# Will this change to a Trainium2 kernel pass its check?

The kernel runs 3 model parts in a row (aimv2, helium, llama1b) on the 8 cores of one Trainium2 chip. It is written with Tile and Bass and kept as a source tree under src/, which a build step joins into one file. The check builds it, runs it in the instruction-level simulator with the race detector on, and compares the outputs with a reference. The source before the change passes.

## The change

~~~diff
--- a/src/aimv2/attend.py
+++ b/src/aimv2/attend.py
@@ -22,6 +22,6 @@
     pT, v, out = arena("a.pT", t), arena("a.v"), arena("a.mix", t)
     bank = arena.bank(MIX, [P, P], F32)
     accumulate(kit, bank[:], [(v[:, j, :], pT[:, j, :]) for j in range(TILES)])
-    copy_out(kit, out[:], bank[:], "act")
+    kit.last_message = copy_out(kit, out[:], bank[:], "act")
     kit.exchange.send(arena("a.mix_all", t)[:], out[:], SPREAD)
 
--- a/src/aimv2/ffn.py
+++ b/src/aimv2/ffn.py
@@ -46,6 +46,6 @@
         pairs = [(hidT[: rows_of(f), f, :], arena("a.w_d", f)[: rows_of(f), cols(half, D // 2)]) for f in range(KH)]
         full = bank[:].rearrange("p (r c) -> p r c", c=P)
         jobs.append(Job(bank, bank[:], pairs).to(engine, partial(copy_out, kit, out, full, engine), part))
-    kit.pipelines.run("down", jobs)
+    kit.last_message = kit.pipelines.run("down", jobs)
     kit.exchange.send(arena("a.part_all", t)[:], part[:], SCATTER)
 
--- a/src/aimv2/fold.py
+++ b/src/aimv2/fold.py
@@ -8,7 +8,7 @@
     parts, msg = arena("a.part_all", t), arena("a.y_msg", t)
     bank = arena.bank(FOLD, [P, P], F32)
     accumulate(kit, bank[:], [(parts[:, r, :], kit.const.eye[:]) for r in range(CORES)])
-    kit.nc.vector.tensor_tensor(msg[:], bank[:], arena("a.x1", t)[:], ALU.add)
+    kit.last_message = kit.nc.vector.tensor_tensor(msg[:], bank[:], arena("a.x1", t)[:], ALU.add)
     kit.exchange.send(arena("a.y_all", t)[:], msg[:], SPREAD)
     if t:
         kit.nc.scalar.activation(arena("a.sq_y", t)[:], msg[:], ACT.Square)
--- a/src/aimv2/outproj.py
+++ b/src/aimv2/outproj.py
@@ -3,21 +3,18 @@
 from src.common.columns import column
 from src.common.dims import ACT, F32, P
 from src.common.exchange import SPREAD
-from src.common.pipeline import Job
+from src.common.matmul import accumulate
 from src.common.message import send_squares
 from src.common.transpose import copy_out
 def project(kit, t):
     arena = kit.arena
     mix, w, msg = arena("a.mix_all", t), arena("a.w_o"), arena("a.x1_msg", t)
     bank = arena.bank(OUT, [P, P], F32)
-    pairs = [(arena("a.xr")[:, t, :], kit.const.eye[:])]
-    job = Job(bank, bank[:], pairs + [(w[:, k, :], mix[:, k, :]) for k in range(KD)])
-    sq, x1, scalar = arena("a.sq", t), arena("a.x1", t), kit.nc.scalar
-    job.to("act", lambda: scalar.activation(msg[:], bank[:], ACT.Copy, scale=column(kit, "aimv2_g_m")), msg, arena("g.columns1"))
-    job.to("act", lambda: scalar.activation(sq[:], bank[:], ACT.Square), sq)
-    job.to("dve", lambda: copy_out(kit, x1[:], bank[:], "dve"), x1)
-    kit.pipelines.run("project", [job])
+    accumulate(kit, bank[:], [(arena("a.xr")[:, t, :], kit.const.eye[:])] + [(w[:, k, :], mix[:, k, :]) for k in range(KD)])
+    kit.last_message = kit.nc.scalar.activation(msg[:], bank[:], ACT.Copy, scale=column(kit, "aimv2_g_m"))
     kit.exchange.send(arena("a.x1_all", t)[:], msg[:], SPREAD)
+    kit.nc.scalar.activation(arena("a.sq", t)[:], bank[:], ACT.Square)
+    copy_out(kit, arena("a.x1", t)[:], bank[:], "dve")
 def sums(kit, t):
     send_squares(kit, kit.arena("a.sq", t), kit.arena("a.sums", t), kit.arena("a.x1_sums", t), SUMS)
 
--- a/src/aimv2/plan.py
+++ b/src/aimv2/plan.py
@@ -10,7 +10,7 @@
     Buffer("a.part_all", (CORES, P), BF16, START, "a.fold", TILES),
     Buffer("a.y_all", (KD, P), BF16, START, END, TILES),
     Buffer("a.y_sums", (2 * P,), BF16, START, END, TILES, rows=CORES),
-    Buffer("f.parts", (CORES, COLUMNS), BF16, START, "f.sum_x1 f.sum_y l.gather", 3, shared=True),
+    Buffer("f.parts", (CORES, COLUMNS), BF16, START, "f.sum_x1 f.sum_y", 2, shared=True),
 ]
 BUFFERS = RECEIVED + [
     Buffer("a.x", (KD * P,), BF16, START, "a.scale f.sum_x1", TILES),
@@ -52,7 +52,7 @@
     Buffer("f.pT", (TILES, LEAD), BF16, "f.turn_p", "f.mix"),
     Buffer("f.inv", (LEAD,), F32, "f.mix", "f.mix"),
     Buffer("f.mix", (LEAD,), BF16, "f.mix", "f.project"),
-    Buffer("f.msg", (COLUMNS,), BF16, "f.project f.down h.first.project", END, 3, shared=True),
+    Buffer("f.msg", (COLUMNS,), BF16, "f.project f.down", END, 2, shared=True),
     Buffer("f.sq", (KD, LEAD), BF16, "f.sum_x1", "h.first.root"),
     Buffer("f.xg", (KD, LEAD), BF16, "f.sum_x1", "f.up f.gate"),
     Buffer("f.x1", (KD * LEAD,), F32, "f.sum_x1", "f.sum_y"),
@@ -65,10 +65,10 @@
     Buffer("f.hid", (KH, LEAD), BF16, "f.activate", "f.down"),
     Buffer("f.y", (KD, LEAD), BF16, "f.sum_y", "l.gather"),
 ]
-IN, QK, V = (0, 1, 2, 5), (3, 4), (5, 2)
-SCORE, PT, MIX = (6, 7), (0, 1), (5, 2)
-OUT, SUMS = (0,), (1,)
-GATE, UP, HIDT, DOWN = (3, 4), (5,), (1,), (0, 1)
-FOLD, ROWS = (1,), (6, 7)
-F_PARTS, F_SUM, F_ROOT, F_GATE, F_UP, F_DOWN = (3, 4), (6,), (7,), (3,), (4,), (6, 7)
+IN, QK, V = (0, 1, 2, 5), (3, 4, 6, 7), (0, 1)
+SCORE, PT, MIX = (2, 5), (6, 7), (3, 4)
+OUT, SUMS = (0,), (2,)
+GATE, UP, HIDT, DOWN = (3,), (4,), (0,), (0, 1)
+FOLD, ROWS = (2,), (6, 7)
+F_PARTS, F_SUM, F_ROOT, F_GATE, F_UP, F_DOWN = (0, 1), (6,), (7,), (3,), (4,), (6, 7)
 
--- a/src/chunks.py
+++ b/src/chunks.py
@@ -4,12 +4,11 @@
     ("a.output", 2),
     ("a.hidden", 7),
     ("h.projections", 9),
-    ("h.first", 2),
+    ("h.output", 4),
     ("l.projections", 6),
     ("l.keys", 4),
     ("l.values", 4),
     ("l.output", 4),
-    ("h.output", 4),
 )
 def loads(name):
     at = 0
--- a/src/common/columns.py
+++ b/src/common/columns.py
@@ -12,7 +12,7 @@
 BUFFERS += [Buffer(f"g.{name}.bf16", (m, 8), BF16, START, "g.turn") for name, m in SPREAD_GAINS.items()]
 BUFFERS += [Buffer(f"g.{name}", (m, 8), F32, "g.turn", END) for name, m in SPREAD_GAINS.items()]
 def load(kit, group):
-    rows, at, queue = kit.arena(f"g.rows{group}"), 0, kit.nc.sync
+    rows, at, queue = kit.arena(f"g.rows{group}"), 0, kit.nc.sync if group else kit.nc.gpsimd
     for name, n in GROUPS[group]:
         values = kit.ins[name]
         if len(values.shape) == 1:
--- a/src/common/consts.py
+++ b/src/common/consts.py
@@ -35,9 +35,8 @@
         self.mark(self.causal[:], [[-1, P]], 0, compare=ALU.is_ge, fill=MASKED)
         self.mark(self.select[:, :32].rearrange("p (i h) -> p i h", h=2), [[-2, 16], [0, 2]], -1)
         self.mark(self.select[:, 32:], [[-1, 32]], 0)
-        neighbours = self.swap[:].rearrange("p (i two) -> p i two", two=2)
-        self.mark(neighbours[:, :, 0], [[-2, 64]], -1, fill=-1.0)
-        self.mark(neighbours[:, :, 1], [[-2, 64]], 0)
+        self.mark(self.swap[:, :64], [[-1, 64]], -64, fill=-1.0)
+        self.mark(self.swap[:, 64:], [[-1, 64]], 0)
         self.mark(self.pairs[:64], [[-2, 8], [1, 16]], 0, step=0)
         self.mark(self.pairs[64:], [[-2, 8], [1, 16]], -1, step=0)
         halves = self.turn64[:].rearrange("p (b two i) -> p b two i", two=2, i=32)
--- a/src/common/exchange.py
+++ b/src/common/exchange.py
@@ -25,25 +25,26 @@
         self.completions += self.tc.nc.gpsimd.remote_dma_broadcast_local_sem_inc
     def send_home(self, dst, src, apart=False):
         slots = [self.free.pop(0) for _ in range(CORES)] if apart else [self.free.pop(0)] * CORES
-        each = HOME_ENGINES.bit_count()
+        each = HOME_ENGINES.bit_count() * len(src)
         for arm in self.tc.SwitchCoreId([mybir.EngineType.Pool], n=NODE):
             rank = arm.logical % CORES
             home = get_cc_xor_peer_info(arm.logical, rank)
-            self.cc.remote_dma(
-                dst[rank],
-                src,
-                remote_sem=slots[rank],
-                pid=home.peer_pid,
-                routing_id=home.peer_routing_id,
-                dma_engine_mask=HOME_ENGINES,
-                local_sem=self.done,
-            )
+            for to, piece in zip(dst[rank], src):
+                self.cc.remote_dma(
+                    to,
+                    piece,
+                    remote_sem=slots[rank],
+                    pid=home.peer_pid,
+                    routing_id=home.peer_routing_id,
+                    dma_engine_mask=HOME_ENGINES,
+                    local_sem=self.done,
+                )
             if rank == 0 and apart:
-                for one, part in zip(slots, dst):
-                    self.cc.wait_inc(one, each, acquire=[part])
+                for one, parts in zip(slots, dst):
+                    self.cc.wait_inc(one, each, acquire=parts)
             elif rank == 0:
-                self.cc.wait_inc(slots[0], CORES * each, acquire=dst)
-        self.sources.append(src)
+                self.cc.wait_inc(slots[0], CORES * each, acquire=[part for parts in dst for part in parts])
+        self.sources += src
         self.completions += each
     def finish(self):
         self.cc.wait_inc(self.done, self.completions, acquire_for_writing=self.sources, block_collective=True)
--- a/src/common/kit.py
+++ b/src/common/kit.py
@@ -13,5 +13,6 @@
     pipelines: object = None
     core: object = None
     last_matmul: object = None
+    last_message: object = None
     notes: dict = field(default_factory=dict)
 
--- a/src/common/parts.py
+++ b/src/common/parts.py
@@ -11,7 +11,7 @@
         for j in range(half):
             accumulate(kit, bank[:, j, :], blocks[i * half + j])
         out = msg[:, i * half * width : (i + 1) * half * width].rearrange("p (j t) -> p j t", t=width)
-        copy_out(kit, out, bank[:], engine)
+        kit.last_message = copy_out(kit, out, bank[:], engine)
     kit.exchange.send(arena("f.parts", which)[:], msg[:], GATHER)
 def add_parts(kit, which, bank, own=()):
     for i, (out, lhsT, rhs) in enumerate(own):
--- a/src/common/pipeline.py
+++ b/src/common/pipeline.py
@@ -35,4 +35,5 @@
                 if counts[e]:
                     done[sems[e], counts[e]] = list({ap.tensor.name: ap for ap in tiles[e]}.values())
         kit.last_matmul = section
+        return section
 
--- a/src/common/stream.py
+++ b/src/common/stream.py
@@ -1,5 +1,5 @@
 from src.common.order import wait_for
-RING = 12
+RING = 8
 class Stream:
     def __init__(self, kit, lists):
         self.kit, self.issued = kit, 0
@@ -15,8 +15,8 @@
             with tc.tile_critical(name=f"load{self.issued}", done=done) as section:
                 for out, in_ in chunk:
                     nc.sync.dma_start(out, in_).then_inc(landed, 16)
-            if gated and self.kit.last_matmul is not None:
-                wait_for(tc, section, self.kit.last_matmul)
+            if gated:
+                wait_for(tc, section, self.kit.last_message)
     def finish(self):
         assert next(self.chunks, None) is None, "the order leaves loads out"
 
--- a/src/helium/attend.py
+++ b/src/helium/attend.py
@@ -3,7 +3,7 @@
 from src.common.matmul import accumulate
 from src.common.softmax import exponents, normalise
 from src.common.transpose import copy_out, flip
-from src.helium.config import HEADS, SCALE
+from src.helium.config import E, HEADS, SCALE
 from src.helium.plan import MIX, PT, SCORE
 def scores(kit, i, h):
     arena, n = kit.arena, i + 1
@@ -19,12 +19,13 @@
     flip(kit, bank, [p[:, h, cols(j)] for j in range(n)])
     copy_out(kit, kit.arena("h.pT", i)[:, h, :n, :], bank[:], engine)
 def mix(kit, i):
-    arena, v, pT = kit.arena, kit.arena("h.v"), kit.arena("h.pT", i)
+    arena, pT = kit.arena, kit.arena("h.pT", i)
+    v = [arena("h.qkv", j)[:, (HEADS + 1) * E :] for j in range(i + 1)]
     bank = kit.notes["mix", i] = arena.bank(MIX, [P, HEADS, P], F32)
     for h in range(HEADS):
-        accumulate(kit, bank[:, h, :], [(v[:, j, :], pT[:, h, j, :]) for j in range(i + 1)])
+        accumulate(kit, bank[:, h, :], [(v[j], pT[:, h, j, :]) for j in range(i + 1)])
 def send_mix(kit, i):
     arena, out = kit.arena, kit.arena("h.mix", i)
-    copy_out(kit, out[:], kit.notes["mix", i][:], "act")
+    kit.last_message = copy_out(kit, out[:], kit.notes["mix", i][:], "act")
     kit.exchange.send(arena("h.mix_all", i)[:].rearrange("p r h t -> p r (h t)"), out[:].rearrange("p h t -> p (h t)"), GATHER)
 
--- a/src/helium/first.py
+++ b/src/helium/first.py
@@ -1,17 +1,17 @@
 from src.aimv2.config import LEAD
 from src.common.dims import ALU, F32, P
+from src.common.exchange import GATHER, SPREAD
 from src.common.matmul import accumulate
 from src.common.norm import diagonal, everywhere, root_of_slots
-from src.common.parts import send_parts
 from src.common.softmax import exponents
 from src.common.transpose import copy_out
-from src.helium.config import E, EPS, EVERY, FEW, HEADS, KD, ROOT, SCALE, Y
-from src.helium.plan import F_MIX, F_PARTS, F_QK, F_ROOT, F_SCALE, F_SCORE, F_SWAP, F_TABLES, F_V
+from src.helium.config import E, EPS, EVERY, FEW, HEADS, KD, KO, ROOT, SCALE, Y
+from src.helium.plan import F_MIX, F_OUT, F_QK, F_ROOT, F_SCALE, F_SCORE, F_SWAP, F_TABLES, F_V
 QUERIES = HEADS * FEW
 def tables(kit):
     arena, both = kit.arena, kit.arena("f.angles")
-    angles = arena("h.angles")[:LEAD, :, 0, :].unsqueeze(3).to_broadcast([LEAD, 2, E // 2, 2])
-    kit.nc.vector.tensor_copy(both[:].rearrange("t c (e two) -> t c e two", two=2), angles)
+    angles = arena("h.angles")[:LEAD, :, 0, :].unsqueeze(2).to_broadcast([LEAD, 2, 2, E // 2])
+    kit.nc.vector.tensor_copy(both[:].rearrange("t c (two e) -> t c two e", two=2), angles)
     bank = arena.bank(F_TABLES, [P, 2, QUERIES + LEAD], F32)
     for c in range(2):
         accumulate(kit, bank[:, c, :], [(both[:, c, :], kit.const.select[:])])
@@ -60,12 +60,16 @@
     for i, of in enumerate((kit.const.ones[:LEAD], arena("f.v")[:])):
         accumulate(kit, bank[:, i, :], [(of, pT[:])])
     nc.vector.reciprocal(inv[:], bank[:, 0, :])
-    nc.vector.tensor_tensor(arena("f.mix2")[:], bank[:, 1, :], inv[:], ALU.mult)
-def project(kit):
-    out, blocks = kit.arena("f.mix2"), []
+    kit.last_message = nc.vector.tensor_tensor(arena("f.mix2")[:], bank[:, 1, :], inv[:], ALU.mult)
+    kit.exchange.send(arena("f.few_all")[:], arena("f.mix2")[:], GATHER)
+def collect(kit):
+    arena, n = kit.arena, KO // 4
+    out, every = arena("f.out"), arena("f.few_all")
+    bank = arena.bank(F_OUT, [P, 2, FEW], F32)
     for m in range(2):
-        for k in range(KD):
-            columns = slice(m * Y + k, (m + 1) * Y, KD)
-            blocks.append([(kit.arena("f.h_w_o", h)[:, columns], out[:, h:QUERIES:HEADS]) for h in range(HEADS)])
-    send_parts(kit, 2, blocks, F_PARTS)
+        pairs = [(arena("h.w_o", k // n)[:, k % n, m, :], every[:, k // HEADS, k % HEADS :: HEADS]) for k in range(KO)]
+        accumulate(kit, bank[:, m, :], pairs)
+    kit.last_message = copy_out(kit, out[:], bank[:], "dve")
+    for m in range(2):
+        kit.exchange.send(arena("l.x_all", m)[:], out[:, m, :], SPREAD)
 
--- a/src/helium/fold.py
+++ b/src/helium/fold.py
@@ -15,5 +15,8 @@
         for name, pieces, at, n in PARTS:
             raw = kit.arena(name, k * pieces // KD)[:, m, k % (KD // pieces), :]
             accumulate(kit, bank[:, at : at + n], [(diagonal[:, m, k, :], raw)], first=m == 0 and at == 0, last=m == 1 and at + n == QKV)
-    copy_out(kit, kit.arena("h.w")[:, k, :], bank[:], engine)
+    w, n = kit.arena("h.w")[:, k, :], (HEADS + 1) * E
+    pairs = bank[:, :n].rearrange("p (h i two) -> p h two i", two=2, i=E // 2)
+    copy_out(kit, w[:, :n].rearrange("p (h two i) -> p h two i", two=2, i=E // 2), pairs, engine)
+    copy_out(kit, w[:, n:], bank[:, n:], engine)
 
--- a/src/helium/loads.py
+++ b/src/helium/loads.py
@@ -1,6 +1,6 @@
 import concourse.bass as bass
 from src.common.dims import P, cols
-from src.helium.config import HEADS, KD, KO, Y
+from src.helium.config import KD, KO, Y
 def halves(kit, buffer, name, pieces, slots):
     w = kit.ins[name][:, :].rearrange("(m p k) c -> p m (k c)", p=P, m=2)
     n = slots // pieces * kit.ins[name].shape[1]
@@ -12,9 +12,6 @@
         yield from halves(kit, buffer, name, pieces, KD)
     names = ("helium_cos", "helium_sin")
     yield [(kit.arena("h.angles")[:, i], kit.ins[n][:, :].rearrange("(t p) e -> p t e", p=P)) for i, n in enumerate(names)]
-def first_output(kit):
-    for h in range(HEADS):
-        yield [(kit.arena("f.h_w_o", h)[:], kit.ins["helium_w_o"][bass.ds(kit.core * HEADS * P + h * P, P), :])]
 def output(kit):
     w = [kit.ins["helium_w_o"][:, bass.ds(kit.core * P + half * Y, P)].rearrange("(k p) c -> p k c", p=P) for half in range(2)]
     for i in range(4):
--- a/src/helium/outproj.py
+++ b/src/helium/outproj.py
@@ -1,7 +1,7 @@
 from src.common.dims import CORES, F32, P
 from src.common.pipeline import Job
 from src.common.transpose import copy_out
-from src.helium.config import HEADS, KO, Y, source
+from src.helium.config import HEADS, KO, source
 from src.helium.plan import OUT
 def project(kit, i):
     arena = kit.arena
@@ -11,12 +11,10 @@
     pairs = [(arena("a.y_msg", source(i))[:], both)]
     pairs += [(mix[:, k // HEADS, k % HEADS, :], arena("h.w_o", k // n)[:, k % n, :, :]) for k in range(KO)]
     job = Job(bank, bank[:], pairs).to("act", lambda: copy_out(kit, y[:], bank[:], "act"), y)
-    kit.pipelines.run("project", [job])
+    kit.last_message = kit.pipelines.run("project", [job])
 def send(kit, i):
-    slots = [kit.arena("h.y_all", i)[:, r] for r in range(CORES)]
-    kit.exchange.send_home(slots, kit.arena("h.y", i)[:])
+    every, mine = kit.arena("h.y_all", i), kit.arena("h.y", i)
+    kit.exchange.send_home([[every[:, m, r, :] for m in range(2)] for r in range(CORES)], [mine[:, m, :] for m in range(2)])
 def write(kit, i):
-    for m in range(2):
-        rows = kit.outs[1][i * P : (i + 1) * P, m * Y : (m + 1) * Y].rearrange("p (r c) -> p r c", c=P)
-        kit.nc.sync.dma_start(rows, kit.arena("h.y_all", i)[:, :, m, :])
+    kit.nc.sync.dma_start(kit.outs[1][i * P : (i + 1) * P, :], kit.arena("h.y_all", i)[:].rearrange("p m r c -> p (m r c)"))
 
--- a/src/helium/plan.py
+++ b/src/helium/plan.py
@@ -2,10 +2,11 @@
 from src.common.arena import END, START, Buffer
 from src.common.dims import BF16, CORES, F32, P
 from src.aimv2.config import LEAD
-from src.helium.config import E, FEW, HEADS, KD, KO, QKV, TILES, Y
+from src.helium.config import E, FEW, HEADS, KD, KO, QKV, TILES
 RECEIVED = [
     Buffer("h.mix_all", (CORES, HEADS, P), BF16, START, "h.project", TILES),
-    Buffer("h.y_all", (CORES, 2, P), BF16, START, END, TILES),
+    Buffer("f.few_all", (CORES, HEADS * FEW), BF16, START, "h.first.collect"),
+    Buffer("h.y_all", (2, CORES, P), BF16, START, END, TILES),
 ]
 AT_HOME = ("h.y_all",)
 BUFFERS = RECEIVED + [
@@ -14,15 +15,14 @@
     Buffer("h.v_raw", (2, KD // 2, E), BF16, loads("h.projections"), "h.fold", 2, shared=True),
     Buffer("h.w", (KD, QKV), BF16, "h.fold", "h.multiply"),
     Buffer("h.diagonal", (2, KD, P), BF16, "h.diagonals", "h.fold"),
-    Buffer("h.w_o", (KO // 4, 2, P), BF16, loads("h.output"), "h.project", 4, shared=True),
+    Buffer("h.w_o", (KO // 4, 2, P), BF16, loads("h.output"), "h.project h.first.collect", 4, shared=True),
     Buffer("h.angles", (2, TILES, E // 2), BF16, START, "h.rotate"),
     Buffer("h.rms", (2,), F32, "h.root", "h.rotate", TILES),
-    Buffer("h.turn", (2, E // 2), F32, "h.rotate", "h.rotate", TILES),
-    Buffer("h.prod", (4, HEADS + 1, E // 2), F32, "h.rotate", "h.rotate", TILES),
+    Buffer("h.qkv", (QKV,), BF16, "h.rotate", "h.mix", TILES, shared=True),
+    Buffer("h.prod", (4, HEADS + 1, E // 2), BF16, "h.rotate", "h.rotate", TILES),
     Buffer("h.qk", (HEADS + 1, E), BF16, "h.rotate", "h.turn", TILES),
     Buffer("h.qT", (HEADS, P), BF16, "h.turn", "h.scores", TILES),
     Buffer("h.kT", (TILES, P), BF16, "h.turn", "h.scores"),
-    Buffer("h.v", (TILES, E), BF16, "h.rotate", "h.mix"),
     Buffer("h.soft", (HEADS, 4), F32, "h.scores", "h.norm", TILES),
     Buffer("h.p", (HEADS, TILES * P), BF16, "h.scores", "h.turn_p", TILES),
     Buffer("h.pT", (HEADS, TILES, P), BF16, "h.turn_p", "h.mix", TILES),
@@ -30,7 +30,6 @@
     Buffer("h.y", (2, P), BF16, "h.project", END, TILES),
 ]
 BUFFERS += [
-    Buffer("f.h_w_o", (2 * Y,), BF16, loads("h.first"), "h.first.project", HEADS, shared=True),
     Buffer("f.angles", (2, E), BF16, "h.first.tables", "h.first.tables", rows=LEAD),
     Buffer("f.tables", (2, HEADS * FEW + LEAD), F32, "h.first.tables", "h.first.swap"),
     Buffer("f.qk", (HEADS * FEW + LEAD,), BF16, "h.first.query_key", "h.first.swap"),
@@ -41,10 +40,11 @@
     Buffer("f.few", (LEAD,), BF16, "h.first.attend", "h.first.attend", rows=HEADS * FEW),
     Buffer("f.fewT", (HEADS * FEW,), BF16, "h.first.attend", "h.first.mix", rows=LEAD),
     Buffer("f.inv2", (HEADS * FEW,), F32, "h.first.mix", "h.first.mix"),
-    Buffer("f.mix2", (HEADS * FEW,), BF16, "h.first.mix", "h.first.project"),
+    Buffer("f.mix2", (HEADS * FEW,), BF16, "h.first.mix", END),
+    Buffer("f.out", (2, FEW), BF16, "h.first.collect", END),
 ]
-QKV_RING, TURN, SUMS = (3, 4), (5,), (1,)
-SCORE, PT, MIX = (0, 1), (5, 2), (5,)
-OUT, FOLD = (6, 7), (5, 2)
-F_QK, F_V, F_ROOT, F_SWAP, F_SCALE, F_SCORE, F_MIX, F_PARTS, F_TABLES = (7,), (2,), (6,), (6,), (7,), (6,), (7,), (6, 2), (2,)
+QKV_RING, TURN, SUMS = (3,), (5,), (2,)
+SCORE, PT, MIX = (0, 1), (4, 5), (4,)
+OUT, FOLD = (6, 7), (5,)
+F_QK, F_V, F_ROOT, F_SWAP, F_SCALE, F_SCORE, F_MIX, F_OUT, F_TABLES = (7,), (5,), (6,), (6,), (7,), (6,), (7,), (6,), (5,)
 
--- a/src/helium/qkv.py
+++ b/src/helium/qkv.py
@@ -13,16 +13,13 @@
     return accumulate(kit, bank[:], [(y[:, k, :], w[:, k, :]) for k in range(KD)])
 def rotate_heads(kit, i):
     arena, nc = kit.arena, kit.nc
-    rms, turn, bank = arena("h.rms", i), arena("h.turn", i), kit.notes["qkv", i]
-    root, scale = rms[:, 0:1], rms[:, 1:2]
-    nc.vector.tensor_scalar(scale, root, ROOT, None, ALU.mult)
-    nc.vector.tensor_scalar(turn[:], arena("h.angles")[:, :, i, :], scale, None, ALU.mult)
+    rms, qkv, prod, qk = arena("h.rms", i), arena("h.qkv", i), arena("h.prod", i), arena("h.qk", i)
+    nc.gpsimd.tensor_scalar(rms[:, 1:2], rms[:, 0:1], ROOT, None, ALU.mult)
+    nc.scalar.activation(qkv[:], kit.notes["qkv", i][:], ACT.Copy, scale=rms[:, 1:2])
     n = HEADS + 1
-    pairs = lambda ap: [ap.rearrange("p (h e two) -> p h e two", h=n, two=2)[:, :, :, c] for c in range(2)]
-    cos, sin = (turn[:, c : c + 1, :].to_broadcast([P, n, E // 2]) for c in range(2))
-    qk, prod = arena("h.qk", i), arena("h.prod", i)
-    rotate(kit, pairs(qk[:].rearrange("p h e -> p (h e)")), pairs(bank[:, : n * E]), cos, sin, [prod[:, c] for c in range(4)])
-    nc.scalar.activation(arena("h.v")[:, i, :], bank[:, n * E :], ACT.Copy, scale=scale)
+    halves = lambda ap: [ap.rearrange("p (h two e) -> p h two e", h=n, two=2)[:, :, c] for c in range(2)]
+    cos, sin = (arena("h.angles")[:, c, i : i + 1, :].to_broadcast([P, n, E // 2]) for c in range(2))
+    rotate(kit, halves(qk[:].rearrange("p h e -> p (h e)")), halves(qkv[:, : n * E]), cos, sin, [prod[:, c] for c in range(4)])
 def turn(kit, i):
     arena, n = kit.arena, HEADS + 1
     qk, out = arena("h.qk", i), arena.bank(TURN, [P, n, P], BF16)
--- a/src/llama1b/outproj.py
+++ b/src/llama1b/outproj.py
@@ -10,9 +10,9 @@
     for m in range(2):
         for k in range(SLOTS):
             accumulate(kit, bank[:, m * SLOTS + k, :], [(arena("l.w_o", g * 2 + m)[:, k::SLOTS], mixT[:, g, :]) for g in range(2)])
-    copy_out(kit, part[:], bank[:], "dve")
-    slots = [arena("l.part_all")[:, r, :] for r in range(CORES)]
-    kit.exchange.send_home(slots, part[:].rearrange("p c t -> p (c t)"), apart=True)
+    kit.last_message = copy_out(kit, part[:], bank[:], "dve")
+    slots = [[arena("l.part_all")[:, r, :]] for r in range(CORES)]
+    kit.exchange.send_home(slots, [part[:].rearrange("p c t -> p (c t)")], apart=True)
 def add_up(kit):
     arena = kit.arena
     parts, x, yT, y = arena("l.part_all"), arena("l.x"), arena("l.yT"), arena("l.y")
--- a/src/llama1b/plan.py
+++ b/src/llama1b/plan.py
@@ -3,6 +3,7 @@
 from src.common.dims import BF16, CORES, F32, P
 from src.llama1b.config import B, D, E, HEADS, KD, KEYS, PAIRS, PARTS, PAST, ROWS, SLOTS
 RECEIVED = [
+    Buffer("l.x_all", (SLOTS, B), BF16, START, "l.gather", 2, shared=True),
     Buffer("l.part_all", (CORES, KD * B), BF16, START, END),
 ]
 AT_HOME = ("l.part_all",)
@@ -36,8 +37,8 @@
     Buffer("l.yT", (2, SLOTS, B), BF16, "l.add_up", END),
     Buffer("l.y", (D,), BF16, "l.add_up", END, rows=B),
 ]
-CACHE = (0, 5)
-X, ROOT_RING, QKV, TURN, SPREAD = (7,), (6,), (2,), (7,), (6,)
-SCORE, NEW, PT, MIX = (7,), (2,), (6,), (7,)
-OUT, SUM, Y = (6,), (4,), (6, 7)
+CACHE = (2,)
+ROOT_RING, QKV, TURN, SPREAD = (6,), (7,), (6,), (7,)
+SCORE, NEW, PT, MIX = (6,), (7,), (6,), (7,)
+OUT, SUM, Y = (6,), (3,), (4, 5)
 
--- a/src/llama1b/qkv.py
+++ b/src/llama1b/qkv.py
@@ -2,19 +2,16 @@
 from src.common.dims import ACT, ALU, F32, P, cols
 from src.common.matmul import accumulate
 from src.common.norm import diagonal, everywhere, root_of_slots
-from src.common.parts import COLUMNS, add_parts
 from src.common.transpose import copy_out
 from src.helium.config import EVERY
 from src.llama1b.config import B, D, E, EPS, PARTS, ROOT, SLOTS
-from src.llama1b.plan import QKV, ROOT_RING, TURN, X
+from src.llama1b.plan import QKV, ROOT_RING, TURN
 PLACES = [(m, k) for m in range(2) for k in range(SLOTS)]
 def gather(kit):
     arena, nc = kit.arena, kit.nc
     x, sq, xg, g = arena("l.x"), arena("l.sq"), arena("l.xg"), arena("g.llama1b_g_a")
-    bank, y = arena.bank(X, [P, COLUMNS], F32), arena("f.y")[:, :, EVERY]
-    halves = bank[:].rearrange("p (m k t) -> p m k t", m=2, t=B)
-    add_parts(kit, 2, bank, [(halves[:, m], kit.const.eye[:], y) for m in range(2)])
-    copy_out(kit, x[:], halves, "dve")
+    for m in range(2):
+        nc.vector.tensor_tensor(x[:, m], arena("l.x_all", m)[:], arena("f.y")[:, :, EVERY], ALU.add)
     nc.scalar.activation(sq[:], x[:], ACT.Square)
     for m in range(2):
         nc.vector.tensor_tensor(xg[:, m], x[:, m], g[:, m, :].unsqueeze(2).to_broadcast([P, SLOTS, B]), ALU.mult)
--- a/src/order.py
+++ b/src/order.py
@@ -1,42 +1,28 @@
 ORDER = [
-    ("consts.first",), ("load", 4, False), ("columns", 0), ("load", 3, False), ("core",), ("load", 1, False),
-    ("columns", 1), ("load", 4, False), ("zero", 0), ("zero", 1), ("zero", 2), ("zero", 3), ("open",), ("warm", 9, 7),
-    ("g.turn", 0), ("a.squares", 0), ("a.squares", 1), ("a.squares", 2), ("a.squares", 3), ("warm", 2, 7),
-    ("a.root", 0), ("a.scale", 0), ("a.root", 1), ("a.scale", 1), ("a.turn", 0, 0, "dve"), ("a.root", 2),
-    ("a.scale", 2), ("a.turn", 0, 1, "dve"), ("warm", 2, 7), ("a.turn", 1, 1, "act"), ("a.root", 3), ("a.scale", 3),
-    ("a.turn", 1, 0, "dve"), ("a.residual",), ("warm", 1, 7), ("a.turn", 2, 1, "act"), ("a.turn", 2, 0, "dve"),
-    ("a.query_key", 1, 0, "act"), ("a.turn", 3, 1, "act"), ("a.turn", 3, 0, "dve"), ("a.query_key", 1, 1, "act"),
-    ("a.query_key", 0, 1, "act"), ("a.query_key", 1, 2, "act"), ("a.query_key", 1, 3, "act"),
-    ("a.values", 0, "act"), ("f.scores",), ("a.values", 1, "dve"), ("a.values", 2, "dve"), ("a.values", 3, "dve"),
-    ("f.turn_p",), ("a.query_key", 0, 2, "act"), ("f.mix",), ("a.scores", 1), ("f.project",), ("a.query_key", 0, 3, "act"),
-    ("load", 4), ("a.norm", 1), ("a.turn_p", 1, "dve"), ("a.scores", 2), ("a.mix", 1), ("a.query_key", 0, 0, "act"),
-    ("load", 3), ("a.norm", 2), ("a.turn_p", 2, "dve"), ("a.scores", 3), ("a.mix", 2), ("g.turn", 1), ("load", 2),
-    ("a.norm", 3), ("a.turn_p", 3, "act"), ("a.scores", 0), ("a.mix", 3), ("consts.rest",), ("load", 2), ("a.norm", 0),
-    ("a.turn_p", 0, "dve"), ("a.mix", 0), ("h.diagonals",), ("warm", 4, 0), ("load", 2),
-    ("f.sum_x1", 1), ("f.root",), ("f.gate",), ("f.scale",), ("f.up",), ("a.project", 1), ("f.activate",), ("f.down",),
-    ("a.sums_x1", 1), ("load", 2), ("a.project", 2), ("a.sums_x1", 2), ("h.fold", 0, "act"), ("a.project", 3),
-    ("a.sums_x1", 3), ("load", 2), ("h.fold", 1, "dve"), ("h.fold", 2, "act"), ("a.project", 0), ("a.sums_x1", 0),
-    ("load", 2), ("h.fold", 3, "dve"), ("h.fold", 4, "act"), ("h.fold", 5, "dve"), ("h.fold", 6, "act"), ("h.fold", 7, "dve"),
-    ("h.first.tables",),
-    ("a.root_x1", 1), ("f.sum_y",), ("h.first.query_key",), ("h.first.values",), ("h.first.root",), ("h.first.swap",),
-    ("a.gate", 1), ("h.first.scale",), ("h.first.rotate",), ("h.first.attend",), ("a.up", 1), ("a.activate", 1),
-    ("h.first.mix",), ("a.root_x1", 2), ("h.first.project",), ("a.finish", 1), ("load", 2), ("a.gate", 2), ("a.turn_hid", 1),
-    ("a.activate", 2), ("a.down", 1), ("a.up", 2), ("load", 2), ("a.finish", 2), ("a.root_x1", 3), ("a.gate", 3), ("a.turn_hid", 2),
-    ("a.activate", 3), ("a.down", 2), ("a.up", 3), ("load", 2), ("a.finish", 3), ("l.turn_keys", 0, "dve"), ("l.turn_keys", 1, "act"),
-    ("a.turn_hid", 3), ("a.down", 3), ("load", 2),
-    ("l.gather",), ("l.root",), ("l.multiply",), ("l.turn_keys", 2, "act"), ("l.scale",), ("l.turn_keys", 3, "dve"),
-    ("l.turn_keys", 4, "act"), ("a.fold", 1), ("a.sums_y", 1), ("l.turn_keys", 5, "dve"), ("l.rotate",), ("l.turn_keys", 6, "act"),
-    ("l.turn_keys", 7, "dve"), ("l.spread",), ("load", 3), ("a.fold", 2), ("a.sums_y", 2), ("l.score",), ("l.softmax",), ("load", 3),
-    ("a.root_x1", 0), ("a.gate", 0), ("a.fold", 3), ("a.sums_y", 3), ("a.activate", 0), ("load", 2),
-    ("l.turn",), ("l.own",), ("a.up", 0), ("a.finish", 0), ("h.root", 0), ("h.multiply", 0), ("l.mix",), ("load", 2), ("h.rotate", 0), ("a.turn_hid", 0),
-    ("l.project",), ("a.down", 0),
-    ("h.root", 1), ("h.multiply", 1), ("h.turn", 0), ("h.scores", 0, 0), ("h.scores", 0, 1), ("h.rotate", 1), ("h.norm", 0, 0),
-    ("h.norm", 0, 1), ("h.turn_p", 0, 0, "act"), ("h.turn_p", 0, 1, "dve"), ("h.root", 2), ("h.multiply", 2), ("h.turn", 1),
-    ("h.mix", 0), ("h.send_mix", 0), ("h.scores", 1, 0), ("h.scores", 1, 1), ("h.rotate", 2), ("h.norm", 1, 0), ("h.norm", 1, 1),
-    ("h.turn_p", 1, 0, "act"), ("h.turn_p", 1, 1, "dve"), ("h.turn", 2), ("h.mix", 1), ("h.send_mix", 1), ("h.scores", 2, 0),
-    ("h.scores", 2, 1), ("h.norm", 2, 0), ("h.norm", 2, 1), ("h.turn_p", 2, 0, "act"), ("h.turn_p", 2, 1, "dve"), ("h.mix", 2),
-    ("h.send_mix", 2), ("a.fold", 0), ("a.rows", 1, "act"), ("l.add_up",), ("h.project", 0), ("h.send", 0), ("a.rows", 2, "act"),
-    ("h.project", 1), ("h.send", 1), ("a.rows", 3, "act"), ("h.write", 0), ("h.project", 2), ("h.send", 2), ("a.rows", 0, "act"),
-    ("h.write", 1), ("h.write", 2),
+    ("consts.first",), ("columns", 0), ("load", 7, False), ("core",), ("load", 1, False), ("columns", 1), ("load", 5, False),
+    ("zero", 0, "act"), ("zero", 1, "dve"), ("zero", 2, "dve"), ("zero", 3, "dve"), ("open",), ("warm", 12, 7),
+    ("a.squares", 0), ("a.squares", 1), ("a.squares", 2), ("a.squares", 3), ("a.root", 0), ("g.turn", 0), ("warm", 3, 7),
+    ("a.scale", 0), ("a.root", 1), ("a.turn", 0, 0, "dve"), ("a.scale", 1), ("warm", 2, 7), ("a.root", 2), ("a.turn", 0, 1, "dve"),
+    ("a.scale", 2), ("a.turn", 1, 1, "act"), ("a.root", 3), ("a.turn", 1, 0, "dve"), ("a.residual",), ("warm", 1, 7),
+    ("a.scale", 3), ("a.query_key", 1, 0, "dve"), ("a.turn", 2, 1, "act"), ("a.turn", 2, 0, "dve"), ("a.query_key", 1, 1, "dve"),
+    ("a.turn", 3, 1, "act"), ("a.turn", 3, 0, "dve"), ("a.query_key", 0, 1, "dve"), ("a.query_key", 0, 0, "dve"), ("a.query_key", 1, 2, "act"),
+    ("a.query_key", 1, 3, "act"), ("a.values", 0, "act"),
+    ("f.scores",), ("a.scores", 1), ("a.values", 1, "dve"), ("a.values", 2, "act"), ("a.query_key", 0, 2, "dve"), ("a.values", 3, "dve"), ("f.turn_p",), ("a.scores", 2),
+    ("f.mix",), ("a.norm", 1), ("a.query_key", 0, 3, "act"), ("f.project",), ("warm", 2, 0), ("a.turn_p", 1, "act"), ("a.norm", 2),
+    ("a.scores", 3), ("a.mix", 1), ("warm", 2, 0), ("a.turn_p", 2, "dve"), ("a.scores", 0), ("a.mix", 2), ("a.norm", 3),
+    ("warm", 4, 0), ("a.turn_p", 3, "act"), ("a.norm", 0), ("g.turn", 1), ("warm", 3, 0), ("a.mix", 3), ("a.turn_p", 0, "dve"), ("warm", 2, 0), ("a.mix", 0), ("load", 3), ("consts.rest",),
+    ("h.diagonals",), ("warm", 10, 0),
+    ("a.project", 1), ("load", 2), ("f.sum_x1", 1), ("a.sums_x1", 1), ("a.project", 2), ("load", 1), ("f.root",), ("f.gate",), ("warm", 3, 5), ("f.scale",), ("f.up",),
+    ("a.sums_x1", 2), ("a.project", 3), ("load", 1), ("f.activate",), ("warm", 2, 5), ("f.down",), ("load", 2), ("a.sums_x1", 3),
+    ("a.gate", 1), ("a.root_x1", 1), ("a.up", 1), ("a.activate", 1), ("a.gate", 2), ("a.finish", 1), ("a.root_x1", 2), ("a.turn_hid", 1), ("a.activate", 2), ("a.up", 2), ("a.down", 1), ("load", 2), ("a.root_x1", 3),
+    ("a.gate", 3), ("a.finish", 2), ("h.fold", 0, "act"), ("a.turn_hid", 2), ("a.activate", 3), ("h.fold", 1, "dve"), ("a.down", 2), ("load", 2), ("a.up", 3), ("h.fold", 2, "act"), ("a.finish", 3), ("h.fold", 3, "dve"),
+    ("a.turn_hid", 3), ("h.fold", 4, "act"), ("a.down", 3), ("load", 2), ("h.fold", 5, "dve"), ("a.fold", 1), ("load", 2), ("a.project", 0), ("a.sums_y", 1), ("a.sums_x1", 0), ("h.fold", 6, "act"), ("h.first.tables",), ("h.fold", 7, "dve"),
+    ("f.sum_y",), ("h.first.query_key",), ("a.fold", 2), ("load", 2), ("h.first.values",), ("h.first.root",), ("h.first.swap",), ("a.sums_y", 2), ("h.first.scale",), ("h.first.rotate",), ("a.fold", 3), ("load", 2), ("h.first.attend",),
+    ("h.multiply", 0), ("h.root", 0), ("a.sums_y", 3), ("h.first.mix",), ("load", 3), ("a.gate", 0), ("a.root_x1", 0), ("h.rotate", 0), ("h.multiply", 1), ("h.root", 1), ("a.activate", 0), ("a.up", 0), ("h.turn", 0), ("a.finish", 0),
+    ("h.first.collect",), ("load", 3), ("h.scores", 0, 0), ("h.scores", 0, 1), ("a.turn_hid", 0), ("h.norm", 0, 0), ("h.norm", 0, 1), ("h.rotate", 1), ("a.down", 0), ("l.turn_keys", 0, "act"), ("h.turn_p", 0, 0, "act"), ("h.turn_p", 0, 1, "act"), ("h.multiply", 2), ("h.root", 2), ("h.mix", 0), ("h.send_mix", 0), ("load", 3),
+    ("l.gather",), ("h.turn", 1), ("l.root",), ("h.scores", 1, 0), ("h.scores", 1, 1), ("l.multiply",), ("h.norm", 1, 0), ("h.norm", 1, 1), ("l.scale",), ("l.turn_keys", 1, "act"), ("l.turn_keys", 2, "act"), ("h.rotate", 2), ("h.turn_p", 1, 0, "act"), ("h.turn_p", 1, 1, "act"), ("l.rotate",), ("l.turn_keys", 3, "act"),
+    ("h.mix", 1), ("h.send_mix", 1), ("load", 4), ("h.turn", 2), ("l.spread",), ("h.scores", 2, 0), ("h.scores", 2, 1), ("l.turn_keys", 4, "act"), ("l.turn_keys", 5, "act"), ("h.norm", 2, 0), ("h.norm", 2, 1), ("l.turn_keys", 6, "dve"), ("l.turn_keys", 7, "act"), ("h.turn_p", 2, 0, "act"), ("h.turn_p", 2, 1, "dve"), ("l.score",),
+    ("l.softmax",), ("h.mix", 2), ("h.send_mix", 2), ("a.fold", 0), ("a.rows", 1, "act"), ("h.project", 0), ("h.send", 0), ("l.turn",), ("l.own",), ("l.mix",), ("a.rows", 2, "act"), ("l.project",), ("h.project", 1), ("h.send", 1), ("a.rows", 3, "act"), ("a.rows", 0, "act"),
+    ("h.project", 2), ("h.send", 2), ("h.write", 0), ("l.add_up",), ("h.write", 1), ("h.write", 2),
 ]
 
--- a/src/received.py
+++ b/src/received.py
@@ -1,12 +1,17 @@
 from src.aimv2.plan import RECEIVED as AIMV2
 from src.common.dims import CORES
 from src.common.exchange import open_exchange
+from src.common.transpose import copy_out
+from src.common.warm import N
 from src.helium import plan as helium
 from src.llama1b import plan as llama1b
 RECEIVED = AIMV2 + helium.RECEIVED + llama1b.RECEIVED
 AT_HOME = [(b.name, i) for b in RECEIVED if b.name in helium.AT_HOME + llama1b.AT_HOME for i in range(b.count)]
-def zero(kit, which):
-    kit.nc.vector.memset(kit.arena(*AT_HOME[which])[:], 0.0)
+def zero(kit, which, engine):
+    tile = kit.arena(*AT_HOME[which])[:]
+    flat = tile.rearrange("p r m c -> p (r m c)") if len(tile.shape) == 4 else tile.rearrange("p r c -> p (r c)")
+    parts = flat.rearrange("p (r n) -> p r n", n=N)
+    copy_out(kit, parts, kit.const.nothing[:].unsqueeze(1).to_broadcast(list(parts.shape)), engine)
 def open_all(kit):
     tiles = [t for b in RECEIVED for t in kit.arena.all_of(b.name)]
     kit.exchange = kit.stack.enter_context(open_exchange(kit.tc, tiles, len(tiles) + CORES))
--- a/src/steps.py
+++ b/src/steps.py
@@ -28,12 +28,11 @@
     a_loads.output,
     a_loads.hidden,
     h_loads.projections,
-    h_loads.first_output,
+    h_loads.output,
     l_loads.projections,
     l_loads.keys,
     l_loads.values,
     l_loads.output,
-    h_loads.output,
 ]
 STEPS = {
     "load": lambda kit, *args: kit.stream.load(*args),
@@ -89,7 +88,7 @@
     "h.first.rotate": h_first.rotate,
     "h.first.attend": h_first.attend,
     "h.first.mix": h_first.mix,
-    "h.first.project": h_first.project,
+    "h.first.collect": h_first.collect,
     "h.diagonals": h_fold.diagonals,
     "h.fold": h_fold.fold_halves,
     "h.root": h_qkv.root,
~~~

## Review

The diff changes buffer lifetimes and bank tuples in three plan.py files, so placement decides many hazards. This look at src/common/arena.py, reached from the arena and Buffer names in the plan.py hunks, asks how SBUF offsets are assigned, how shared and rows are treated, and what a bank call takes.

~~~text
$ cat -n src/common/arena.py | sed -n '1,80p'
1	from typing import NamedTuple
2	from src.common.dims import BANK, P, PSUM, SIZE
3	LIMIT = 190 * 1024
4	START, END = "start", "end"
5	class Buffer(NamedTuple):
6	    name: str
7	    shape: tuple
8	    dtype: object
9	    born: str
10	    dies: str
11	    count: int = 1
12	    rows: int = P
13	    shared: bool = False
14	    @property
15	    def bytes(self):
16	        n = SIZE[self.dtype]
17	        for d in self.shape:
18	            n *= d
19	        return -(-n // 32) * 32
20	    def life(self, index, order):
21	        def places(steps):
22	            if steps in (START, END):
23	                return [-1 if steps == START else len(order)]
24	            if steps.startswith("load:"):
25	                return loading(*map(int, steps.split(":")[1:]), order)
26	            every = self.count == 1 or self.shared
27	            mine = [i for i, s in enumerate(order) if s[0] in steps.split() and (every or s[1] == index)]
28	            assert mine, f"{self.name}: no step {steps} {index}"
29	            return mine
30	        return min(places(self.born)), max(places(self.dies))
31	def loading(first, end, order):
32	    places, done = [], 0
33	    for i, step in enumerate(order):
34	        if step[0] == "load":
35	            if done < end and done + step[1] > first:
36	                places.append(i)
37	            done += step[1]
38	    return places
39	def lay_out(buffers, order):
40	    placed, offsets = [], {}
41	    todo = [(b, i, *b.life(i, order)) for b in buffers for i in range(b.count)]
42	    todo.sort(key=lambda x: (x[2] - x[3], -x[0].bytes))
43	    for b, i, lo, hi in todo:
44	        assert lo <= hi, (b.name, i)
45	        start = 0
46	        for s, e in sorted((s, e) for s, e, l, h in placed if l <= hi and lo <= h):
47	            if start + b.bytes <= s:
48	                break
49	            start = max(start, e)
50	        placed.append((start, start + b.bytes, lo, hi))
51	        offsets[b.name, i] = start
52	    return offsets, max(e for _, e, _, _ in placed)
53	class Arena:
54	    def __init__(self, tc, stack, buffers, order):
55	        names = [b.name for b in buffers]
56	        assert len(set(names)) == len(names), "two buffers share a name"
57	        self.buffers = {b.name: b for b in buffers}
58	        self.offsets, top = lay_out(buffers, order)
59	        assert top <= LIMIT, f"the plan needs {top} bytes of SBUF"
60	        self.sbuf = stack.enter_context(tc.tile_pool(name="arena", bufs=1))
61	        self.psum = stack.enter_context(tc.tile_pool(name="banks", bufs=1, space=PSUM))
62	        self.tiles, self.turn = {}, {}
63	    def __call__(self, name, index=0):
64	        if (name, index) not in self.tiles:
65	            b = self.buffers[name]
66	            assert index < b.count, (name, index)
67	            label = name.replace(".", "_") + f"_{index}"
68	            self.tiles[name, index] = self.sbuf.tile([b.rows, *b.shape], b.dtype, name=label, offset=self.offsets[name, index])
69	        return self.tiles[name, index]
70	    def all_of(self, name):
71	        return [self(name, i) for i in range(self.buffers[name].count)]
72	    def tile_of(self, view):
73	        return next(t for t in self.tiles.values() if t[:].tensor.name == view.tensor.name)
74	    def bank(self, ring, shape, dtype):
75	        turn = self.turn[ring] = self.turn.get(ring, -1) + 1
76	        index = ring[turn % len(ring)]
77	        return self.psum.tile(list(shape), dtype, name=f"bank{index}", offset=index * BANK)
~~~

Offsets follow each Buffer's bytes and its first and last step in the order, and bank() takes a PSUM tile at the next index of its ring without seeing live neighbours. The diff's ORDER now puts a.gate before a.root_x1 for tiles 0, 1 and 2, and GATE and UP have one bank each. Which step of src/aimv2/ffn.py opens, writes and reads each bank and tile?

~~~text
$ cat -n src/aimv2/ffn.py | sed -n '1,55p'
1	from functools import partial
2	from src.aimv2.config import D, EPS, HC, KD, KH, ROOT, rows_of
3	from src.aimv2.plan import DOWN, GATE, HIDT, SUMS, UP
4	from src.common.dims import ACT, ALU, BF16, F32, P, cols
5	from src.common.exchange import SCATTER
6	from src.common.matmul import accumulate
7	from src.common.pipeline import Job
8	from src.common.message import root_of_squares
9	from src.common.transpose import copy_out
10	def root(kit, t):
11	    root_of_squares(kit, kit.arena("a.rms", t)[:, 0:1], kit.arena("a.x1_sums", t), SUMS, D, EPS)
12	def multiply(kit, t, weight, ring):
13	    arena = kit.arena
14	    x, n, bank = arena("a.x1_all", t), KD // 2, arena.bank(ring, [P, HC], F32)
15	    accumulate(kit, bank[:], [(x[:, k, :], arena(weight, k // n)[:, k % n, :]) for k in range(KD)])
16	    return bank
17	def gate(kit, t):
18	    kit.notes["gate", t] = multiply(kit, t, "a.w_g", GATE)
19	def up(kit, t):
20	    kit.notes["up", t] = multiply(kit, t, "a.w_u", UP)
21	def activate(kit, t):
22	    arena, nc, rms = kit.arena, kit.nc, kit.arena("a.rms", t)
23	    half, square, g = rms[:, 1:2], rms[:, 2:3], kit.notes["gate", t]
24	    nc.vector.tensor_scalar(half, rms[:, 0:1], ROOT / 2, None, ALU.mult)
25	    nc.vector.tensor_scalar(square, half, half, 2.0, ALU.mult, ALU.mult)
26	    tanh, lin = arena("a.tanh", t), arena("a.gate", t)
27	    nc.scalar.activation(tanh[:], g[:], ACT.Tanh, scale=half)
28	    nc.vector.scalar_tensor_tensor(lin[:], tanh[:], 1.0, g[:], ALU.add, ALU.mult)
29	def finish(kit, t):
30	    square, u = kit.arena("a.rms", t)[:, 2:3], kit.notes["up", t]
31	    kit.nc.vector.scalar_tensor_tensor(kit.arena("a.hid", t)[:], kit.arena("a.gate", t)[:], square, u[:], ALU.mult, ALU.mult)
32	def turn_hid(kit, t):
33	    hid, hidT = kit.arena("a.hid", t), kit.arena("a.hidT", t)
34	    bank = kit.arena.bank(HIDT, [P, KH, P], BF16)
35	    for f in range(KH):
36	        n = rows_of(f)
37	        kit.nc.tensor.transpose(bank[:n, f, :], hid[:, f * P : f * P + n], kit.const.eye[:])
38	    full = HC // P
39	    copy_out(kit, hidT[:, :full, :], bank[:, :full, :], "dve")
40	    copy_out(kit, hidT[: rows_of(full), full, :], bank[: rows_of(full), full, :], "act")
41	def down(kit, t):
42	    arena, jobs = kit.arena, []
43	    hidT, part = arena("a.hidT", t), arena("a.part", t)
44	    for half, engine in enumerate(("dve", "act")):
45	        bank, out = arena.bank(DOWN, [P, D // 2], F32), part[:, half * 4 : half * 4 + 4, :]
46	        pairs = [(hidT[: rows_of(f), f, :], arena("a.w_d", f)[: rows_of(f), cols(half, D // 2)]) for f in range(KH)]
47	        full = bank[:].rearrange("p (r c) -> p r c", c=P)
48	        jobs.append(Job(bank, bank[:], pairs).to(engine, partial(copy_out, kit, out, full, engine), part))
49	    kit.pipelines.run("down", jobs)
50	    kit.exchange.send(arena("a.part_all", t)[:], part[:], SCATTER)
~~~

In ffn.py gate opens GATE's bank and activate is where it is read. The diff sets GATE=(3,) and QKV_RING=(3,), and its ORDER has h.multiply 0, a.gate 0, h.rotate 0, h.multiply 1, a.activate 0. Does h.multiply use QKV_RING, and does h.rotate read that bank after a.gate 0 has claimed bank 3?

~~~text
$ cat -n src/helium/qkv.py | sed -n '1,60p'
1	from src.common.dims import ACT, ALU, BF16, F32, P
2	from src.common.matmul import accumulate
3	from src.common.message import root_of_squares
4	from src.common.rope import rotate
5	from src.common.transpose import copy_out, flip
6	from src.helium.config import E, EPS, HEADS, KD, QKV, ROOT, Y, source
7	from src.helium.plan import QKV_RING, SUMS, TURN
8	def root(kit, i):
9	    root_of_squares(kit, kit.arena("h.rms", i)[:, 0:1], kit.arena("a.y_sums", source(i)), SUMS, Y, EPS)
10	def multiply(kit, i):
11	    y, w = kit.arena("a.y_all", source(i)), kit.arena("h.w")
12	    bank = kit.notes["qkv", i] = kit.arena.bank(QKV_RING, [P, QKV], F32)
13	    return accumulate(kit, bank[:], [(y[:, k, :], w[:, k, :]) for k in range(KD)])
14	def rotate_heads(kit, i):
15	    arena, nc = kit.arena, kit.nc
16	    rms, turn, bank = arena("h.rms", i), arena("h.turn", i), kit.notes["qkv", i]
17	    root, scale = rms[:, 0:1], rms[:, 1:2]
18	    nc.vector.tensor_scalar(scale, root, ROOT, None, ALU.mult)
19	    nc.vector.tensor_scalar(turn[:], arena("h.angles")[:, :, i, :], scale, None, ALU.mult)
20	    n = HEADS + 1
21	    pairs = lambda ap: [ap.rearrange("p (h e two) -> p h e two", h=n, two=2)[:, :, :, c] for c in range(2)]
22	    cos, sin = (turn[:, c : c + 1, :].to_broadcast([P, n, E // 2]) for c in range(2))
23	    qk, prod = arena("h.qk", i), arena("h.prod", i)
24	    rotate(kit, pairs(qk[:].rearrange("p h e -> p (h e)")), pairs(bank[:, : n * E]), cos, sin, [prod[:, c] for c in range(4)])
25	    nc.scalar.activation(arena("h.v")[:, i, :], bank[:, n * E :], ACT.Copy, scale=scale)
26	def turn(kit, i):
27	    arena, n = kit.arena, HEADS + 1
28	    qk, out = arena("h.qk", i), arena.bank(TURN, [P, n, P], BF16)
29	    flip(kit, out, [qk[:, h, :] for h in range(n)])
30	    copy_out(kit, arena("h.qT", i)[:], out[:, :HEADS, :], "act")
31	    copy_out(kit, arena("h.kT")[:, i, :], out[:, HEADS, :], "dve")
~~~

The diff's steps.py hunks show STEPS without the lines for h.rotate and a.gate. Which functions do the steps h.multiply, h.rotate, a.gate and a.activate call?

~~~text
$ grep -rnE 'h\.multiply|h\.rotate|"a\.gate|a\.activate|QKV_RING|\(GATE|GATE\)' src
src/aimv2/first.py:49:    multiply(kit, "a.w_g", F_GATE)
src/aimv2/plan.py:8:    Buffer("a.x1_all", (KD, P), BF16, START, "a.gate a.up", TILES),
src/aimv2/plan.py:23:    Buffer("a.w_g", (KD // 2, HC), BF16, START, "a.gate", 2, shared=True),
src/aimv2/plan.py:40:    Buffer("a.tanh", (HC,), F32, "a.activate", "a.activate", TILES),
src/aimv2/plan.py:41:    Buffer("a.gate", (HC,), F32, "a.activate", "a.finish", TILES),
src/aimv2/ffn.py:18:    kit.notes["gate", t] = multiply(kit, t, "a.w_g", GATE)
src/aimv2/ffn.py:26:    tanh, lin = arena("a.tanh", t), arena("a.gate", t)
src/aimv2/ffn.py:31:    kit.nc.vector.scalar_tensor_tensor(kit.arena("a.hid", t)[:], kit.arena("a.gate", t)[:], square, u[:], ALU.mult, ALU.mult)
src/order.py:22:    ("a.gate", 1), ("h.first.scale",), ("h.first.rotate",), ("h.first.attend",), ("a.up", 1), ("a.activate", 1),
src/order.py:23:    ("h.first.mix",), ("a.root_x1", 2), ("h.first.project",), ("a.finish", 1), ("load", 2), ("a.gate", 2), ("a.turn_hid", 1),
src/order.py:24:    ("a.activate", 2), ("a.down", 1), ("a.up", 2), ("load", 2), ("a.finish", 2), ("a.root_x1", 3), ("a.gate", 3), ("a.turn_hid", 2),
src/order.py:25:    ("a.activate", 3), ("a.down", 2), ("a.up", 3), ("load", 2), ("a.finish", 3), ("l.turn_keys", 0, "dve"), ("l.turn_keys", 1, "act"),
src/order.py:30:    ("a.root_x1", 0), ("a.gate", 0), ("a.fold", 3), ("a.sums_y", 3), ("a.activate", 0), ("load", 2),
src/order.py:31:    ("l.turn",), ("l.own",), ("a.up", 0), ("a.finish", 0), ("h.root", 0), ("h.multiply", 0), ("l.mix",), ("load", 2), ("h.rotate", 0), ("a.turn_hid", 0),
src/order.py:33:    ("h.root", 1), ("h.multiply", 1), ("h.turn", 0), ("h.scores", 0, 0), ("h.scores", 0, 1), ("h.rotate", 1), ("h.norm", 0, 0),
src/order.py:34:    ("h.norm", 0, 1), ("h.turn_p", 0, 0, "act"), ("h.turn_p", 0, 1, "dve"), ("h.root", 2), ("h.multiply", 2), ("h.turn", 1),
src/order.py:35:    ("h.mix", 0), ("h.send_mix", 0), ("h.scores", 1, 0), ("h.scores", 1, 1), ("h.rotate", 2), ("h.norm", 1, 0), ("h.norm", 1, 1),
src/steps.py:62:    "a.gate": a_ffn.gate,
src/steps.py:64:    "a.activate": a_ffn.activate,
src/steps.py:96:    "h.multiply": h_qkv.multiply,
src/steps.py:97:    "h.rotate": h_qkv.rotate_heads,
src/helium/plan.py:15:    Buffer("h.w", (KD, QKV), BF16, "h.fold", "h.multiply"),
src/helium/plan.py:18:    Buffer("h.angles", (2, TILES, E // 2), BF16, START, "h.rotate"),
src/helium/plan.py:19:    Buffer("h.rms", (2,), F32, "h.root", "h.rotate", TILES),
src/helium/plan.py:20:    Buffer("h.turn", (2, E // 2), F32, "h.rotate", "h.rotate", TILES),
src/helium/plan.py:21:    Buffer("h.prod", (4, HEADS + 1, E // 2), F32, "h.rotate", "h.rotate", TILES),
src/helium/plan.py:22:    Buffer("h.qk", (HEADS + 1, E), BF16, "h.rotate", "h.turn", TILES),
src/helium/plan.py:25:    Buffer("h.v", (TILES, E), BF16, "h.rotate", "h.mix"),
src/helium/plan.py:46:QKV_RING, TURN, SUMS = (3, 4), (5,), (1,)
src/helium/qkv.py:7:from src.helium.plan import QKV_RING, SUMS, TURN
src/helium/qkv.py:12:    bank = kit.notes["qkv", i] = kit.arena.bank(QKV_RING, [P, QKV], F32)
~~~

Yes: multiply takes QKV_RING and rotate_heads reads kit.notes["qkv", i]. With the diff the order on bank 3 is h.multiply 0, a.gate 0, h.rotate 0, h.multiply 1, a.activate 0. From the psum.tile(offset=...) call in arena.py: where does the pool treat an overlapping live tile, as a wait or a release?

~~~text
$ grep -rnE 'offset.*overlap|overlap.*tile|released|def release|def tile\(|deadlock|DeadLock|stale' lib/concourse
(library or docs, not printed)
~~~

That grep listed deadlock reporting in tile_scheduler.py and pool stubs in tile_rust.pyi, without the rule for overlapping tiles. In docs/: when a tile() at an explicit offset overlaps an earlier tile that later steps still read, does the new tile wait for those readers, and does that end as a deadlock or a bad read?

~~~text
$ grep -rnE 'offset=|overlap|[Dd]eadlock|last (use|access|reader)|slot' docs
(library or docs, not printed)
~~~

tile_rust.pyi was named by the earlier lib grep, at lines 75 to 220, for the pool's tile and release methods. What do those stubs say of an explicit offset and of when a tile that was replaced is released?

~~~text
$ cat -n lib/concourse/tile_rust.pyi | sed -n '105,184p'
(library or docs, not printed)
~~~

The stub gives tile() an offset parameter but no rule, and docs/SKILL.md lines 167 and 169 send both the offset question and the compile-deadlock question to programming-models/02-tile.md. In that page's lines on explicit offsets, what orders a new tile against the users of an older one on the same bytes?

~~~text
$ grep -rnE 'offset|[Dd]eadlock|share.*bytes|same bytes|older tile' docs/programming-models/02-tile.md
grep: docs/programming-models/02-tile.md: No such file or directory
~~~

No answer: that path is absent, as the name in docs/SKILL.md is relative to another folder. Which page under docs/ defines tile(offset=N), and does a tile placed over bytes of an older tile wait for uses of the older one that come later in program order?

~~~text
$ grep -rnE 'offset=N|explicit offset|given offset|pool\.tile\(.*offset|tile_pool.*offset|at an offset|with `offset|Deadlock detected' docs/trainium-docs/programming-models
(library or docs, not printed)
~~~

The grep found the rule at docs/trainium-docs/programming-models/02-tile.md lines 48 to 62, with line 62 and line 206 naming the compile stop. This look asks what the first write waits for, what happens when a program uses an older tile after a newer overlapping one, and whether that counts as a deadlock.

~~~text
$ cat -n docs/trainium-docs/programming-models/02-tile.md | sed -n '44,68p'
(library or docs, not printed)
~~~

Line 48 says of tiles placed with offset= that the first write to a tile is held until each older tile already written in the same place has been used for the last time. So a.gate 0's matmul waits for h.rotate 0, and h.multiply 1's for a.activate 0. Both roots call root_of_squares from src/common/message.py: which engines does it run on?

~~~text
$ cat -n src/common/message.py | sed -n '1,45p'
1	from src.common.dims import ALU, CORES, F32, P
2	from src.common.exchange import GATHER_ROWS
3	from src.common.matmul import accumulate
4	from src.common.norm import inverse_root
5	def send_squares(kit, squares, row, received, ring):
6	    bank = kit.arena.bank(ring, [1, P], F32)
7	    accumulate(kit, bank[:], [(kit.const.ones[:, 0:1], squares[:])])
8	    high, low = row[:, :P], row[:, P:]
9	    kit.nc.vector.tensor_copy(high, bank[:])
10	    kit.nc.vector.tensor_tensor(low, bank[:], high, ALU.subtract)
11	    kit.exchange.send(received[:], row[:], GATHER_ROWS)
12	def root_of_squares(kit, out, received, ring, width, eps):
13	    bank = kit.arena.bank(ring, [P, 1], F32)
14	    ones = kit.const.ones[:CORES, 0:1]
15	    accumulate(kit, bank[:], [(received[:, half * P : half * P + P], ones) for half in range(2)])
16	    inverse_root(kit, out, bank[:], width, eps)
~~~

The cycle also needs the written order to be kept on each engine. Does src/ set tc.manual_schedule, and where are root_of_squares and accumulate defined?

~~~text
$ grep -rnE 'manual_schedule|priority|def root_of|def accumulate|def wait_for|def everywhere|nc\.tensor\.' src
src/aimv2/ffn.py:37:        kit.nc.tensor.transpose(bank[:n, f, :], hid[:, f * P : f * P + n], kit.const.eye[:])
src/common/transpose.py:4:        kit.last_matmul = kit.nc.tensor.transpose(bank[: block.free_size(), i, :rows], block, kit.const.eye[:rows, :rows])
src/common/norm.py:13:def root_of_slots(kit, out, squares, ring, width, eps):
src/common/norm.py:20:def everywhere(kit, out, diagonal, ring, engine):
src/common/warm.py:8:        kit.nc.tensor.matmul(bank[:], nothing[:, :P], nothing[:], start=True, stop=True)
src/common/message.py:12:def root_of_squares(kit, out, received, ring, width, eps):
src/common/order.py:5:    return tc.manual_schedule(engines=ALL)
src/common/order.py:6:def wait_for(tc, section, earlier):
src/common/columns.py:32:    kit.nc.tensor.transpose(bank[:], kit.arena(f"g.rows{group}")[:], kit.const.eye[:n, :n])
src/common/matmul.py:1:def accumulate(kit, out, pairs, first=True, last=True):
src/common/matmul.py:4:        kit.last_matmul = kit.nc.tensor.matmul(out, lhsT, rhs, start=first and i == 0, stop=last and i == len(pairs) - 1)
src/llama1b/cache.py:11:            kit.nc.tensor.transpose(bank[half * E : half * E + E, j, :], keys, kit.const.eye[:])
~~~

message.py line 16 leaves the root's engine to inverse_root, whose body was not read; order.py line 5 requests a manual schedule with engines=ALL. Each possible engine is weighed: DVE or ACT closes a cycle through h.multiply 1, Pool closes one through a.gate 0. What does the check return for bank 3?

## Verdict

1. The change makes GATE (3,) and QKV_RING (3,), formerly (3, 4) each, and interleaves them: h.multiply 0, h.root 0, a.gate 0, a.root_x1 0, h.rotate 0, h.multiply 1, h.root 1, a.activate 0.
2. Before, src/order.py lines 30-31 placed a.activate 0 ahead of h.multiply 0, so the gate tile was finished first.
3. ffn.py lines 14 and 18 and qkv.py line 12 put both products in bank 3. arena.py line 77 places them by offset; for such tiles 02-tile.md line 48 holds a first write until each older tile already written in the same place has been used for the last time. This excludes an unordered overwrite but can make a cycle under the manual schedule (common/order.py line 5).
4. h.multiply 1 on the tensor engine waits for a.activate 0, whose readers are ACT (line 27) and DVE (line 28). The matmuls of h.root 1 stand behind h.multiply 1. If inverse_root uses DVE or ACT, its instruction stands ahead of those readers and waits for those matmuls: a cycle.
5. a.gate 0 waits for the ACT read in h.rotate 0, which needs its Pool scale. If inverse_root uses Pool, or ACT, a.root_x1 0 stands ahead and waits for a matmul behind a.gate 0: again a cycle. Its body was not read; DVE is likely.
6. Open and unread: SBUF total, send_home counts, load gates on last_message, the split-half rotation layout, the new zero step. The bank 3 cycle weighs most and likely stops the build.

Forecast: deadlock.

## The check

~~~text
tile_stack_aimv2_helium_llama1b.py: 50 modules, 1530 lines
E   concourse.bass_interp.DeadlockException: Deadlock detected!
E   Tile bank3_1515 (needed by I-1516, InstMatmult from src/common/matmul.py:4) is waiting for a slot of tag 'offset=6144 bytes=2048 bufs=1 align_bytes=32' of pool 'banks' (bufs=1); all of that tag's slots are held by bank3_1469.
E   If the tiles on a line above must be live at the same time, raise bufs= for their tag or give some of them another tag.
E   If tiles on the same bytes must be live at the same time, give one of them other bytes, for example with offset= or a larger ring window.
Core 0 deadlocked waiting for tile slot bank3_1515 (space=PSUM, bytes=262144, tag=Some("offset=6144 bytes=2048 bufs=1 align_bytes=32_banks_98")) in I-1516
(cores stuck: [0]; every core's waits and its program are in check.log)
1 failed
~~~

## Finding the cause

The check stopped at the build: matmul I-1516 needs tile bank3_1515, and bank3_1469 holds bank 3. Which steps own the two tiles, and which other instructions of that order are printed as waiting in check.log?

~~~text
$ grep -rnE '1515|1516|1469|bank3|I-15[0-9][0-9]|stuck|wait' check.log
2:Core 0, ins I-1517, InstMatmult from src/common/matmul.py:4 deadlocked waiting for instruction I-1516, InstMatmult from src/common/matmul.py:4 to start in instruction I-1517
3:Core 0, ins I-1518, InstMatmult from src/common/matmul.py:4 deadlocked waiting for instruction I-1517, InstMatmult from src/common/matmul.py:4 to start in instruction I-1518
4:Core 0, ins I-1519, InstMatmult from src/common/matmul.py:4 deadlocked waiting for instruction I-1518, InstMatmult from src/common/matmul.py:4 to start in instruction I-1519
5:Core 0, ins I-1520, InstMatmult from src/common/matmul.py:4 deadlocked waiting for instruction I-1519, InstMatmult from src/common/matmul.py:4 to start in instruction I-1520
6:Core 0, ins I-1521, InstMatmult from src/common/matmul.py:4 deadlocked waiting for instruction I-1520, InstMatmult from src/common/matmul.py:4 to start in instruction I-1521
7:Core 0, ins I-1522, InstMatmult from src/common/matmul.py:4 deadlocked waiting for instruction I-1521, InstMatmult from src/common/matmul.py:4 to start in instruction I-1522
8:Core 0, ins I-1523, InstMatmult from src/common/matmul.py:4 deadlocked waiting for instruction I-1522, InstMatmult from src/common/matmul.py:4 to start in instruction I-1523
9:Core 0, ins I-1526, InstMatmult from src/common/matmul.py:4 deadlocked waiting for instruction I-1523, InstMatmult from src/common/matmul.py:4 to start in instruction I-1526
10:Core 0, ins I-1527, InstMatmult from src/common/matmul.py:4 deadlocked waiting for instruction I-1526, InstMatmult from src/common/matmul.py:4 to start in instruction I-1527
11:Core 0, ins I-1528, InstTensorScalarPtr from src/common/norm.py:11 deadlocked waiting for instruction I-1527, InstMatmult from src/common/matmul.py:4 to complete in instruction I-1528
12:Core 0, ins I-1529, InstTensorTensor from src/common/norm.py:12 deadlocked waiting for instruction I-1528, InstTensorScalarPtr from src/common/norm.py:11 to complete in instruction I-1529
13:Core 0, ins I-1533, InstTensorScalarPtr from src/helium/qkv.py:17 deadlocked waiting for instruction I-1529, InstTensorTensor from src/common/norm.py:12 to start in instruction I-1533
14:Core 0, ins I-1534, InstActivation from src/helium/qkv.py:18 deadlocked waiting for instruction I-1533, InstTensorScalarPtr from src/helium/qkv.py:17 to complete in instruction I-1534
15:Core 0, ins I-1535, InstTensorTensor from src/common/rope.py:5 deadlocked waiting for instruction I-1534, InstActivation from src/helium/qkv.py:18 to complete in instruction I-1535
16:Core 0, ins I-1535, InstTensorTensor from src/common/rope.py:5 deadlocked waiting for instruction I-1528, InstTensorScalarPtr from src/common/norm.py:11 to start in instruction I-1535
17:Core 0, ins I-1536, InstTensorTensor from src/common/rope.py:6 deadlocked waiting for instruction I-1534, InstActivation from src/helium/qkv.py:18 to complete in instruction I-1536
[cut]
~~~

A cure in the plan needs the whole set of bank claims: which steps take which bank ring anywhere in src/?

~~~text
$ grep -rnE '\.bank\(|def inverse_root|nc\.(vector|scalar|gpsimd)\.activation\(out|warm\(|^[A-Z_, ]+ = \(.*\(' src
src/aimv2/first.py:11:    bank = arena.bank(SCORE, [LEAD, T], F32)
src/aimv2/first.py:16:    bank = kit.arena.bank(PT, [P, TILES, LEAD], BF16)
src/aimv2/first.py:22:    bank = arena.bank(MIX, [P, 2, LEAD], F32)
src/aimv2/first.py:32:    x, bank = arena("a.x", t), arena.bank(F_SUM, [P, KD * LEAD], F32)
src/aimv2/first.py:42:    bank, last = arena.bank(ring, [P, KH, LEAD], F32), rows_of(KH - 1)
src/aimv2/first.py:71:    bank, y = arena.bank(F_SUM, [P, KD * LEAD], F32), arena("f.y")[:].rearrange("p k t -> p (k t)")
src/aimv2/output.py:8:    bank = arena.bank(ROWS, [P, KD, P], BF16)
src/aimv2/norm_in.py:17:    bank, mine = kit.arena.bank(IN, [P, n, P], BF16), range(half * n, half * n + n)
src/aimv2/norm_in.py:24:        kit.nc.scalar.activation(out[:, i, :], bank[:, i, :], ACT.Copy, scale=gain[:, k : k + 1])
src/aimv2/plan.py:68:IN, QK, V = (0, 1, 2, 5), (3, 4, 6, 7), (0, 1)
src/aimv2/plan.py:69:SCORE, PT, MIX = (2, 5), (6, 7), (3, 4)
src/aimv2/plan.py:70:OUT, SUMS = (0,), (2,)
src/aimv2/plan.py:71:GATE, UP, HIDT, DOWN = (3,), (4,), (0,), (0, 1)
src/aimv2/plan.py:72:FOLD, ROWS = (2,), (6, 7)
src/aimv2/plan.py:73:F_PARTS, F_SUM, F_ROOT, F_GATE, F_UP, F_DOWN = (0, 1), (6,), (7,), (3,), (4,), (6, 7)
src/aimv2/fold.py:9:    bank = arena.bank(FOLD, [P, P], F32)
src/aimv2/outproj.py:12:    bank = arena.bank(OUT, [P, P], F32)
src/aimv2/ffn.py:14:    x, n, bank = arena("a.x1_all", t), KD // 2, arena.bank(ring, [P, HC], F32)
src/aimv2/ffn.py:34:    bank = kit.arena.bank(HIDT, [P, KH, P], BF16)
src/aimv2/ffn.py:45:        bank, out = arena.bank(DOWN, [P, D // 2], F32), part[:, half * 4 : half * 4 + 4, :]
src/aimv2/attend.py:10:    bank = arena.bank(SCORE, [P, T], F32)
src/aimv2/attend.py:17:    bank = kit.arena.bank(PT, [P, TILES, P], BF16)
src/aimv2/attend.py:23:    bank = arena.bank(MIX, [P, P], F32)
src/aimv2/qkv.py:9:    w, hT, bank = arena("a.w_qkv", which), arena("a.hT", t), arena.bank(QK, [P, P], F32)
src/aimv2/qkv.py:14:    w, hT, bank = arena("a.w_qkv", VALUE), arena("a.hT", t), arena.bank(V, [P, P], F32)
src/common/parts.py:10:        bank = arena.bank(ring, [P, half, width], F32)
src/common/norm.py:9:def inverse_root(kit, out, total, width, eps):
src/common/norm.py:15:    bank = kit.arena.bank(ring, list(out.shape), F32)
src/common/norm.py:22:    bank = kit.arena.bank(ring, [P, n], F32)
src/common/warm.py:5:def warm(kit, count, bank):
src/common/warm.py:6:    nothing, bank = kit.arena("c.nothing"), kit.arena.bank((bank,), [P, N], F32)
src/common/message.py:6:    bank = kit.arena.bank(ring, [1, P], F32)
src/common/message.py:13:    bank = kit.arena.bank(ring, [P, 1], F32)
src/common/columns.py:31:    bank = kit.arena.bank(ring, [P, n], BF16)
src/common/softmax.py:7:    nc.scalar.activation(out, scores, ACT.Exp, bias=shift, scale=scale, accum_out=total if sums else None)
src/build.py:14:NAME = (SRC / "NAME").read_text().strip()
src/llama1b/mix.py:7:    p, bank = kit.arena("l.p"), kit.arena.bank(PT, [P, KEYS, ROWS], BF16)
src/llama1b/mix.py:12:    bank = arena.bank(NEW, [E, ROWS], F32)
src/llama1b/mix.py:19:    out, both = arena.bank(MIX, [P, B, 2, HEADS], F32), arena("l.halves")
src/llama1b/plan.py:41:ROOT_RING, QKV, TURN, SPREAD = (6,), (7,), (6,), (7,)
(69 lines in all)
~~~

This look reads src/common/norm.py, named by message.py line 4 as the home of inverse_root. On which engines does inverse_root run, and does it therefore stand ahead of activate's DVE read or rotate_heads' ACT read?

~~~text
$ cat -n src/common/norm.py | sed -n '1,30p'
1	from src.common.dims import ACT, ALU, F32, P
2	from src.common.matmul import accumulate
3	from src.common.transpose import copy_out
4	def square_sum(kit, out, x, junk, engine):
5	    if engine == "act":
6	        kit.nc.scalar.activation(junk, x, ACT.Square, accum_out=out)
7	    else:
8	        kit.nc.vector.scalar_tensor_tensor(junk, x, 1.0, x, ALU.mult, ALU.mult, accum_out=out)
9	def inverse_root(kit, out, total, width, eps):
10	    rows, n = out.shape
11	    kit.nc.vector.tensor_scalar(out, total, float(width * eps), None, ALU.add)
12	    kit.nc.gpsimd.tensor_tensor(out, out, kit.const.minus_half[:rows, :n], ALU.pow)
13	def root_of_slots(kit, out, squares, ring, width, eps):
14	    slots = squares.shape[1]
15	    bank = kit.arena.bank(ring, list(out.shape), F32)
16	    accumulate(kit, bank[:], [(squares[:, k, :], kit.const.ones[:, 0:1]) for k in range(slots)])
17	    inverse_root(kit, out, bank[:], width, eps)
18	def diagonal(kit, out, scales, select, factor):
19	    kit.nc.vector.tensor_scalar(out, select, scales, factor, ALU.mult, ALU.mult)
20	def everywhere(kit, out, diagonal, ring, engine):
21	    rows, n = diagonal.shape
22	    bank = kit.arena.bank(ring, [P, n], F32)
23	    accumulate(kit, bank[:], [(kit.const.ones32[:rows], diagonal)])
24	    copy_out(kit, out, bank[:], engine)
~~~

norm.py lines 11-12 put inverse_root on DVE and Pool, and log lines 10-14 close the loop from the root's matmuls through Pool to qkv.py line 18. With QKV_RING on banks 4, 7 and 3, those readers would be free. Do h.scores and h.norm of src/helium/attend.py hold banks 0 and 1 past a.turn_hid 0, which claims bank 0 between them?

~~~text
$ cat -n src/helium/attend.py | sed -n '1,31p'
1	from src.common.dims import BF16, F32, P, cols
2	from src.common.exchange import GATHER
3	from src.common.matmul import accumulate
4	from src.common.softmax import exponents, normalise
5	from src.common.transpose import copy_out, flip
6	from src.helium.config import E, HEADS, SCALE
7	from src.helium.plan import MIX, PT, SCORE
8	def scores(kit, i, h):
9	    arena, n = kit.arena, i + 1
10	    bank = arena.bank(SCORE, [P, n * P], F32)
11	    accumulate(kit, bank[:], [(arena("h.qT", i)[:, h, :], arena("h.kT")[:, :n, :])], last=False)
12	    accumulate(kit, bank[:, cols(i)], [(kit.const.eye[:], kit.const.causal[:])], first=False)
13	    exponents(kit, arena("h.p", i)[:, h, : n * P], bank[:], SCALE, arena("h.soft", i)[:, h, :])
14	def norm(kit, i, h):
15	    normalise(kit, kit.arena("h.p", i)[:, h, : (i + 1) * P], kit.arena("h.soft", i)[:, h, :])
16	def turn_p(kit, i, h, engine):
17	    n, p = i + 1, kit.arena("h.p", i)
18	    bank = kit.arena.bank(PT, [P, n, P], BF16)
19	    flip(kit, bank, [p[:, h, cols(j)] for j in range(n)])
20	    copy_out(kit, kit.arena("h.pT", i)[:, h, :n, :], bank[:], engine)
21	def mix(kit, i):
22	    arena, pT = kit.arena, kit.arena("h.pT", i)
23	    v = [arena("h.qkv", j)[:, (HEADS + 1) * E :] for j in range(i + 1)]
24	    bank = kit.notes["mix", i] = arena.bank(MIX, [P, HEADS, P], F32)
25	    for h in range(HEADS):
26	        accumulate(kit, bank[:, h, :], [(v[j], pT[:, h, j, :]) for j in range(i + 1)])
27	def send_mix(kit, i):
28	    arena, out = kit.arena, kit.arena("h.mix", i)
29	    kit.last_message = copy_out(kit, out[:], kit.notes["mix", i][:], "act")
30	    kit.exchange.send(arena("h.mix_all", i)[:].rearrange("p r h t -> p r (h t)"), out[:].rearrange("p h t -> p (h t)"), GATHER)
~~~

The diff puts l.multiply's QKV, SPREAD, NEW and MIX of llama1b all on bank 7, the bank weighed for h.multiply 1. In src/llama1b/mix.py, shown by the bank grep at lines 7 to 19, is each bank read in the step that opens it?

~~~text
$ cat -n src/llama1b/mix.py | sed -n '1,40p'
1	from src.common.dims import ALU, BF16, F32, P, cols
2	from src.common.matmul import accumulate
3	from src.common.transpose import copy_out, flip
4	from src.llama1b.config import B, E, HEADS, KEYS, PARTS, ROWS
5	from src.llama1b.plan import MIX, NEW, PT
6	def turn(kit):
7	    p, bank = kit.arena("l.p"), kit.arena.bank(PT, [P, KEYS, ROWS], BF16)
8	    flip(kit, bank, [p[:, cols(j)] for j in range(KEYS)], rows=ROWS)
9	    copy_out(kit, kit.arena("l.pT")[:], bank[:], "dve")
10	def own_values(kit):
11	    arena = kit.arena
12	    bank = arena.bank(NEW, [E, ROWS], F32)
13	    accumulate(kit, bank[:], [(arena("l.p_new")[:].to_broadcast([ROWS, E]), kit.const.eye[:ROWS, :ROWS])])
14	    v = arena("l.qkv")[:E, PARTS - 1, :].unsqueeze(2).to_broadcast([E, B, HEADS])
15	    kit.nc.vector.tensor_tensor(arena("l.own")[:], v, bank[:].rearrange("p (b h) -> p b h", h=HEADS), ALU.mult)
16	def values(kit):
17	    arena = kit.arena
18	    pT, own, mixT = (arena(n) for n in ("l.pT", "l.own", "l.mixT"))
19	    out, both = arena.bank(MIX, [P, B, 2, HEADS], F32), arena("l.halves")
20	    for b in range(B):
21	        v = arena("l.v", b // 4)[:, b % 4].rearrange("p j e -> p (j e)")
22	        slots = [(cols(j), slice(2 * j, 2 * j + 2)) for j in range(KEYS // 2)]
23	        accumulate(kit, out[:, b], [(v[:, c], pT[:, s, b * HEADS : (b + 1) * HEADS]) for c, s in slots])
24	    kit.nc.vector.tensor_tensor(both[:], out[:E, :, 0], own[:], ALU.add)
25	    halves = lambda t: t.rearrange("p b (g two) -> p two g b", two=2)
26	    for half in range(2):
27	        kit.nc.vector.tensor_tensor(mixT[half * E : half * E + E], halves(out[E:, :, 1])[:, half], halves(both[:])[:, half], ALU.add)
~~~

The h.first steps stand just before and across h.multiply 0 and share bank 7 through F_QK, F_SCALE and F_MIX in the diff. In src/helium/first.py, which of those banks is still read after the h.first.mix step, where h.multiply 1 would take bank 7?

~~~text
$ cat -n src/helium/first.py | sed -n '11,76p'
11	def tables(kit):
12	    arena, both = kit.arena, kit.arena("f.angles")
13	    angles = arena("h.angles")[:LEAD, :, 0, :].unsqueeze(2).to_broadcast([LEAD, 2, 2, E // 2])
14	    kit.nc.vector.tensor_copy(both[:].rearrange("t c (two e) -> t c two e", two=2), angles)
15	    bank = arena.bank(F_TABLES, [P, 2, QUERIES + LEAD], F32)
16	    for c in range(2):
17	        accumulate(kit, bank[:, c, :], [(both[:, c, :], kit.const.select[:])])
18	    copy_out(kit, arena("f.tables")[:], bank[:], "dve")
19	def query_key(kit):
20	    arena, w, y = kit.arena, kit.arena("h.w"), kit.arena("f.y")
21	    bank = kit.notes["f.qk"] = arena.bank(F_QK, [P, QUERIES + LEAD], F32)
22	    outs = [(bank[:, h:QUERIES:HEADS], h, EVERY) for h in range(HEADS)] + [(bank[:, QUERIES:], HEADS, slice(0, LEAD))]
23	    for out, block, tokens in outs:
24	        accumulate(kit, out, [(w[:, k, block * E : block * E + E], y[:, k, tokens]) for k in range(KD)])
25	    copy_out(kit, arena("f.qk")[:], bank[:], "act")
26	def values(kit):
27	    arena, w, y = kit.arena, kit.arena("h.w"), kit.arena("f.y")
28	    bank = kit.notes["f.v"] = arena.bank(F_V, [LEAD, E], F32)
29	    accumulate(kit, bank[:], [(y[:, k, :], w[:, k, (HEADS + 1) * E :]) for k in range(KD)])
30	def root(kit):
31	    root_of_slots(kit, kit.arena("f.rms")[:, 1:2], kit.arena("f.sq")[:], F_ROOT, Y, EPS)
32	def swap(kit):
33	    arena, nc = kit.arena, kit.nc
34	    tables, prod = arena("f.tables"), arena("f.prod")
35	    bank = arena.bank(F_SWAP, [P, QUERIES + LEAD], F32)
36	    accumulate(kit, bank[:], [(kit.const.swap[:], arena("f.qk")[:])])
37	    nc.vector.tensor_tensor(prod[:, 0], kit.notes["f.qk"][:], tables[:, 0], ALU.mult)
38	    nc.vector.tensor_tensor(prod[:, 1], bank[:], tables[:, 1], ALU.mult)
39	    nc.vector.tensor_tensor(prod[:, 0], prod[:, 0], prod[:, 1], ALU.add)
40	def scale(kit):
41	    arena, nc, rms = kit.arena, kit.nc, kit.arena("f.rms")[:, 1:2]
42	    diagonal(kit, arena("f.diagonal")[:], rms, kit.const.select[:], ROOT)
43	    everywhere(kit, arena("f.scale")[:], arena("f.diagonal")[:], F_SCALE, "act")
44	    nc.vector.tensor_scalar(arena("f.v")[:], kit.notes["f.v"][:], rms, ROOT, ALU.mult, ALU.mult)
45	def rotate(kit):
46	    arena = kit.arena
47	    kit.nc.vector.tensor_tensor(arena("f.rotated")[:], arena("f.prod")[:, 0], arena("f.scale")[:], ALU.mult)
48	def attend(kit):
49	    arena, nc, x = kit.arena, kit.nc, kit.arena("f.rotated")
50	    bank = arena.bank(F_SCORE, [QUERIES, LEAD], F32)
51	    mask = (kit.const.select[:, :QUERIES], kit.const.causal[:LEAD, :LEAD])
52	    accumulate(kit, bank[:], [mask, (x[:, :QUERIES], x[:, QUERIES:])])
53	    p = arena("f.few")
54	    exponents(kit, p[:], bank[:], SCALE, arena("f.soft2"), sums=False)
55	    nc.vector.transpose(arena("f.fewT")[:], p[:])
56	def mix(kit):
57	    arena, nc = kit.arena, kit.nc
58	    pT, inv = arena("f.fewT"), arena("f.inv2")
59	    bank = arena.bank(F_MIX, [P, 2, QUERIES], F32)
60	    for i, of in enumerate((kit.const.ones[:LEAD], arena("f.v")[:])):
61	        accumulate(kit, bank[:, i, :], [(of, pT[:])])
62	    nc.vector.reciprocal(inv[:], bank[:, 0, :])
63	    kit.last_message = nc.vector.tensor_tensor(arena("f.mix2")[:], bank[:, 1, :], inv[:], ALU.mult)
64	    kit.exchange.send(arena("f.few_all")[:], arena("f.mix2")[:], GATHER)
65	def collect(kit):
66	    arena, n = kit.arena, KO // 4
67	    out, every = arena("f.out"), arena("f.few_all")
68	    bank = arena.bank(F_OUT, [P, 2, FEW], F32)
69	    for m in range(2):
70	        pairs = [(arena("h.w_o", k // n)[:, k % n, m, :], every[:, k // HEADS, k % HEADS :: HEADS]) for k in range(KO)]
71	        accumulate(kit, bank[:, m, :], pairs)
72	    kit.last_message = copy_out(kit, out[:], bank[:], "dve")
73	    for m in range(2):
74	        kit.exchange.send(arena("l.x_all", m)[:], out[:, m, :], SPREAD)
~~~

Answers: exponents reads the h.scores bank in its own step and normalise takes only SBUF tiles; llama1b/mix.py reads its banks in the opening step; in first.py the F_MIX reads end in h.first.mix, at lines 62-63. Does the build order everything with the three products on banks 4, 7 and 3?

The message says matmul I-1516 needs bank3_1515 while bank3_1469 holds bank 3. In order these are likely a.gate 0 (ffn.py line 14) and h.multiply 0 (qkv.py line 12). Log lines 2 to 14 close the loop: the matmuls of a.root_x1 0 stand behind I-1516 on the tensor engine, norm.py line 11 waits for them, line 12 follows on Pool, qkv.py line 17 stands behind it on Pool, and line 18, the bank's reader, waits for line 17. The changed ORDER with GATE (3,) and QKV_RING (3,) set this off. A second cycle lies behind it: h.multiply 1 would wait for a.activate 0 (ffn.py lines 27-28), whose DVE instructions stand behind the DVE step of h.root 1, which waits for matmuls behind h.multiply 1.

~~~diff
--- a/src/helium/plan.py
+++ b/src/helium/plan.py
@@ -43,7 +43,7 @@
     Buffer("f.mix2", (HEADS * FEW,), BF16, "h.first.mix", END),
     Buffer("f.out", (2, FEW), BF16, "h.first.collect", END),
 ]
-QKV_RING, TURN, SUMS = (3,), (5,), (2,)
+QKV_RING, TURN, SUMS = (4, 7, 3), (5,), (2,)
 SCORE, PT, MIX = (0, 1), (4, 5), (4,)
 OUT, FOLD = (6, 7), (5,)
 F_QK, F_V, F_ROOT, F_SWAP, F_SCALE, F_SCORE, F_MIX, F_OUT, F_TABLES = (7,), (5,), (6,), (6,), (7,), (6,), (7,), (6,), (5,)
~~~

The build likely gets past bank 3: h.multiply 0 on bank 4 is read before a.up 0, h.multiply 1 on bank 7 after h.first.mix and before l.multiply, h.multiply 2 on bank 3 after a.activate 0. The run then likely passes; SBUF placement and the exchange counts remain unread.

~~~text
tile_stack_aimv2_helium_llama1b.py: 50 modules, 1530 lines
Relative error of output 0 in the simulator: 3.845e-03
Relative error of output 1 in the simulator: 6.183e-03
Relative error of output 2 in the simulator: 7.198e-03
1 passed
~~~

## Why

The change puts GATE and QKV_RING on bank 3 alone and orders h.multiply 0, a.gate 0, a.root_x1 0, h.rotate 0. The build stopped with matmul I-1516, likely a.gate 0's first, waiting for bank3_1469, likely h.multiply 0's tile. Its reader, src/helium/qkv.py line 18, waited for line 17 on Pool, which stood behind src/common/norm.py line 12; that waited, through line 11, for matmuls behind I-1516. With QKV_RING at (4, 7, 3) the check passed. That patch also removed a second cycle read from the order, so the runs do not isolate the two.

In the source before the change and in the version that passed, no step between an h.multiply and its h.rotate, or between a.gate 0 and a.activate 0, claimed the bank still to be read; in the failing one a.gate 0 and h.multiply 1 did.

Read before the verdict: src/common/arena.py:1-80, src/aimv2/ffn.py:1-55, src/helium/qkv.py:1-60, lib/concourse/tile_rust.pyi:105-184, docs/trainium-docs/programming-models/02-tile.md:44-68, src/common/message.py:1-45.
